# Will this change to a Trainium2 kernel pass its check?

The kernel runs 3 model parts in a row (unet, mamba780, pythia1b) on the 8 cores of one Trainium2 chip. It is written with Tile and Bass and kept as a source tree under src/, which a build step joins into one file. The check builds it, runs it in the instruction-level simulator with the race detector on, and compares the outputs with a reference. The source before the change passes.

## The change

~~~diff
--- a/src/mamba/gates.py
+++ b/src/mamba/gates.py
@@ -3,15 +3,15 @@
 from src.mamba.config import CHUNKS, ORDER, PAIRS, T
 def gate(k, n):
     nc, s = k.nc, k.s
-    done = {(k.pe, 1): [s.wz[:], s.xg[:]], (k.dve, 1): [s.rbc[:], *k.whole(2)], (k.act, 1): [s.gate[:], s.wtmp[:]]}
+    done = {(k.pe, 1): [s.wz[:], s.xg[:]], (k.dve, 1): [s.rbc[:], *k.whole(2)], (k.act, 1): [s.gate[:], s.gtmp[:]]}
     with k.tc.tile_critical(name=f"mamba_gate{n}", done=done):
         for i, c in enumerate(ORDER):
             m = nc.tensor.matmul(k.bank(2 + n % 2, 128, T), lhsT=s.wz[:, c, 128 * n : 128 * n + 128], rhs=s.xg[:, c, :], start=i == 0, stop=i == CHUNKS - 1)
         m.then_inc(k.pe, 1)
         nc.vector.wait_ge(k.pe, 1)
-        nc.vector.tensor_mul(s.wtmp[:], k.bank(2 + n % 2, 128, T), s.rbc[:]).then_inc(k.dve, 1)
+        nc.vector.tensor_mul(s.gtmp[:], k.bank(2 + n % 2, 128, T), s.rbc[:]).then_inc(k.dve, 1)
         nc.scalar.wait_ge(k.dve, 1)
-        nc.scalar.activation(s.gate[:, n, :], s.wtmp[:], FN.Silu).then_inc(k.act, 1)
+        nc.scalar.activation(s.gate[:, n, :], s.gtmp[:], FN.Silu).then_inc(k.act, 1)
 def grams(k):
     nc, s = k.nc, k.s
     with k.tc.tile_critical(name="mamba_grams", done={(k.pe, 1): [s.bcall[:]], (k.act, 1): [s.gt[:], *k.whole(0)], (k.act, 2): [s.spare[:], s.mhalf[:]]}):
--- a/src/mamba/plan.py
+++ b/src/mamba/plan.py
@@ -46,6 +46,7 @@
     ("ss24all", "act", 31392, (8, 24), F32),
     ("y1t", "act", 31488, (24, 192), BF),
     ("r24", "act", 31872, (24, 2), F32),
+    ("gtmp", "act", 31936, (128, 384), F32),
     ("dx", "act", 27648, (128, 2, 768), BF),
     ("mm", "act", 30720, (128, 2, 768), BF),
     ("wtmp", "act", 33792, (128, 384), F32),
--- a/src/mamba/project.py
+++ b/src/mamba/project.py
@@ -84,14 +84,13 @@
     a.wait_ge(k.dve, 26)
     a.activation(s.gate24[:], s.gate24[:], FN.Silu).then_inc(k.act, 1)
     silu(2)
-    ahead(k, FN.Exp, 2).then_inc(k.act, 1)
 def project(k, loads, rows):
     s = k.s
     x = [getattr(s, f"xf{n}")[:] for n in range(5)]
     with exchange.opened(k, [rows[0], s.bcall[:]], 2) as cc:
         exchange.piece(cc, 0, rows)
         done = {(k.pe, 24): [*x, s.sel5[:], s.wu[:], s.wz[:], s.wdb[:], s.dtap[:], s.btap[:], s.ones[:], s.identf[:], s.u[:], s.ub[:], s.sq[:], s.rt[:], s.xg[:], *k.whole(*range(8))],
-                (k.act, 15): [s.bcl[:]], (k.act, 20): [*x, s.spare[:], s.act3[:], s.gate24[:], s.dtv[:], s.sq[:], s.rbc[:], s.dtc[:], s.mhalf[:], *k.whole(0, 2, 7)],
+                (k.act, 15): [s.bcl[:]], (k.act, 19): [*x, s.spare[:], s.act3[:], s.gate24[:], s.dtv[:], s.sq[:], s.rbc[:], s.dtc[:], s.mhalf[:], *k.whole(0, 2, 7)],
                 (k.dve, 26): [*x, s.xg[:], s.gamf[:], s.u[:], s.ub[:], s.rem[:], s.run[:], s.parts[:], s.hi[:], s.rt[:], s.rbc[:], s.gate24[:], s.ones96[:], s.dtc[:], *k.whole(0, 4, 5, 6, 7)],
                 (k.pool, 1): [s.rt[:], s.mhalf[:]]}
         with k.tc.tile_critical(name="mamba_project", done=done):
--- a/src/mamba/tail.py
+++ b/src/mamba/tail.py
@@ -1,4 +1,5 @@
 from src.common import stream
+from src.common.tables import ahead
 from src.common.turn import turn
 from src.common.types import FN, OP
 from src.common.vectors import G_O
@@ -8,7 +9,7 @@
     nc, s = k.nc, k.s
     t, v, a = nc.tensor, nc.vector, nc.scalar
     every = [s.parts[:], s.pexp[:], s.act3[:], s.vdt[:], s.dtt[:], s.g24[:], s.ex24[:], s.m24[:], s.q24[:], s.ones[:], s.ident[:]]
-    done = {(k.pe, 8): [*every, s.bcall[:], s.nsel[:], s.negmask[:], s.dtv[:], s.identf[:], *k.whole(0, 2, 4, 5, 6)], (k.act, 1): [s.ex24[:], *k.whole(4)],
+    done = {(k.pe, 8): [*every, s.bcall[:], s.nsel[:], s.negmask[:], s.dtv[:], s.identf[:], *k.whole(0, 2, 4, 5, 6)], (k.act, 1): [s.ex24[:], s.spare[:], s.mhalf[:], *k.whole(4)],
             (k.dve, 11): [s.mg24[:]], (k.dve, 13): [*every, s.sel[:], s.w24[:], s.gate24[:], s.skipv[:], s.vm[:], s.ss24[:], *k.whole(0, 2, 5, 6)]}
     with k.tc.tile_critical(name="mamba_tail", done=done):
         stream.issue(k, done, loads, depth=4)
@@ -38,6 +39,7 @@
         for n in range(3):
             m = t.matmul(k.bank(6, 1, TAIL, 32), lhsT=s.ones[:, 0:1], rhs=s.q24[:, n, :], start=n == 0, stop=n == 2)
         m.then_inc(k.pe, 1)
+        ahead(k, FN.Exp, 2)
         a.wait_ge(k.pe, 1)
         a.activation(s.ex24[:], k.bank(4, 128, 3 * N), FN.Exp).then_inc(k.act, 1)
         v.tensor_tensor(s.pexp[:], s.parts[0:96, CUT:T].unsqueeze(1).broadcast_to([96, HEADS, TAIL]), s.sel[0:96, :, 0:TAIL], OP.mult).then_inc(k.dve, 1)
--- a/src/pythia/heads.py
+++ b/src/pythia/heads.py
@@ -40,7 +40,7 @@
     turn(k, k.bank(5, 128, B), s.pp[:, 0:S])
     t.wait_ge(k.dve, 11)
     t.matmul(k.bank(5, 128, B, 32), lhsT=s.ones[0:B, :], rhs=s.dg[:], start=True, stop=True).then_inc(k.pe, 1)
-    t.wait_ge(k.dve, 12)
+    t.wait_ge(k.dve, 13)
     for b in range(B):
         for e in range(2):
             m = t.matmul(k.bank(6, 128, 1, B * e + b), lhsT=s.val[:, b, 128 * e : 128 * e + 128], rhs=s.ptk[:, b : b + 1], start=True, stop=True)
@@ -74,12 +74,13 @@
     v.tensor_scalar(s.pp[:, 0 : S + 1], s.pex[:], s.sm[:, 2:3], None, OP.mult).then_inc(k.dve, 1)
     v.wait_ge(k.dve, 10)
     v.tensor_scalar(s.dg[:], s.ident[0:B, 0:B], s.pp[:, S : S + 1], None, OP.mult).then_inc(k.dve, 1)
+    v.wait_ge(k.pe, 7)
+    biased(s.up[:], 7, 0, UP, bu)
     v.wait_ge(k.pe, 8)
     v.tensor_copy(s.ptk[:], k.bank(5, 128, B)).then_inc(k.dve, 1)
     v.tensor_tensor(s.mixf[:], s.qkv[:, 4:6, :], k.bank(5, 128, B, 32).unsqueeze(1).broadcast_to([128, 2, B]), OP.mult).then_inc(k.dve, 1)
-    biased(s.up[:], 7, 0, UP, bu)
     v.wait_ge(k.pe, 9)
-    v.wait_ge(k.dve, 13)
+    v.wait_ge(k.dve, 14)
     v.tensor_tensor(s.mixk[:], s.mixf[:], k.bank(6, 128, 2 * B).rearrange("p (e b) -> p e b", b=B), OP.add).then_inc(k.dve, 1)
 def heads(k):
     nc, s = k.nc, k.s
@@ -94,6 +95,6 @@
         nc.scalar.wait_ge(k.dve, 8)
         nc.scalar.activation(s.pex[:], k.bank(6, B, S + 1), FN.Exp, bias=s.sm[:, 0:1], accum_out=s.sm[:, 1:2]).then_inc(k.act, 1)
         ahead(k, FN.Gelu_apprx_tanh)
-        nc.scalar.wait_ge(k.dve, 14)
+        nc.scalar.wait_ge(k.dve, 12)
         nc.scalar.activation(s.hid[:], s.up[:], FN.Gelu_apprx_tanh).then_inc(k.act, 1)
 
--- a/src/schedule.py
+++ b/src/schedule.py
@@ -33,11 +33,11 @@
 def mamba(k):
     m_pr.project(k, p_loads.hidden(k), proj.rows(k))
     m_in.local_moves(k)
+    gates.gate(k, 0)
     m_tail.tail(k, p_loads.head(k))
     m_out.send_tail(k)
-    gates.gate(k, 0)
+    gates.gate(k, 1)
     p_in.receive(k, m_out.tail)
-    gates.gate(k, 1)
     gates.gate(k, 2)
     gates.grams(k)
 def pythia(k):
~~~

## Review

The change adds tile gtmp at act offset 31936, moves gate 0 and the Exp table load, and reorders the Pythia vector work. Which tiles of src/mamba/plan.py lie across those bytes?

~~~text
$ cat -n src/mamba/plan.py | sed -n '1,80p'
1	from src.common.types import BF, F32
2	TENSORS = [
3	    ("wz", "w_mamba", 0, (128, 12, 384), BF),
4	    ("wmo", "w_mamba", 9216, (128, 24, 192), BF),
5	    ("wu", "w_mamba", 18432, (128, 12, 384), BF),
6	    ("wdt", "w_mamba", 33024, (128, 12, 6), BF),
7	    ("wdb", "w_mamba", 33184, (128, 12, 128), BF),
8	    *[(f"xf{n}", "late", 2560 + 1536 * n, (128, 2, 384), BF) for n in range(5)],
9	    ("mgall0", "late", 0, (128, 8, 384), BF),
10	    ("mgall1", "late", 6144, (128, 8, 384), BF),
11	    ("mgall2", "w_mamba", 0, (128, 8, 384), BF),
12	    ("xg", "act", 0, (128, 12, 384), BF),
13	    ("sel5", "w_unet", 15616, (26, 5, 128), BF),
14	    ("act3", "act", 10752, (128, 3, 384), BF),
15	    ("bcall", "w_unet", 4096, (32, 8, 384), BF),
16	    ("gate", "act", 14592, (128, 3, 384), BF),
17	    ("rbc", "act", 16896, (128, 384), F32),
18	    ("parts", "act", 18432, (128, 384), BF),
19	    ("vdt", "act", 19200, (128, 3, 384), BF),
20	    ("gt", "act", 21504, (128, 768), BF),
21	    *[(f"mloc{n}", "act", 23040 + 768 * n, (128, 384), BF) for n in range(3)],
22	    ("xres", "act", 25344, (128, 3, 192), BF),
23	    *[(f"y1_{n}", "act", 26496 + 384 * n, (128, 192), BF) for n in range(3)],
24	    ("u", "act", 27648, (128, 3, 400), BF),
25	    ("ub", "act", 30048, (128, 400), BF),
26	    ("bcl", "act", 30848, (32, 384), BF),
27	    ("sq", "act", 31648, (128, 4, 384), BF),
28	    ("dtv", "act", 34720, (96, 384), F32),
29	    ("run", "act", 36256, (96, 384), F32),
30	    ("rem", "act", 37792, (96, 384), F32),
31	    ("hi", "act", 39328, (96, 384), BF),
32	    ("rt", "act", 40096, (128, 8), F32),
33	    ("dtt", "act", 40128, (128, 3, 6), F32),
34	    ("pexp", "act", 40224, (96, 6, 24), BF),
35	    ("gate24", "act", 40512, (128, 3, 24), F32),
36	    ("xres24", "late", 10240, (24, 192), BF),
37	    ("ones96", "late", 10624, (96, 384), F32),
38	    ("g24", "act", 27648, (128, 3, 24), BF),
39	    ("ex24", "act", 27808, (128, 3, 6, 24), BF),
40	    ("m24", "act", 28672, (128, 3, 6, 24), BF),
41	    ("w24", "act", 29536, (128, 3, 24), F32),
42	    ("q24", "act", 29824, (128, 3, 24), BF),
43	    ("mg24", "act", 29984, (128, 3, 24), BF),
44	    ("ss24", "act", 30144, (1, 24), F32),
45	    ("mg24all", "act", 30240, (128, 8, 72), BF),
46	    ("ss24all", "act", 31392, (8, 24), F32),
47	    ("y1t", "act", 31488, (24, 192), BF),
48	    ("r24", "act", 31872, (24, 2), F32),
49	    ("dx", "act", 27648, (128, 2, 768), BF),
50	    ("mm", "act", 30720, (128, 2, 768), BF),
51	    ("wtmp", "act", 33792, (128, 384), F32),
52	    ("msq", "act", 35328, (128, 384), BF),
53	    ("ssrow", "act", 36096, (128, 9), F32),
54	    ("ssall", "const", 9504, (128, 8, 9), F32),
55	    ("r2", "act", 36160, (128, 6), F32),
56	]
~~~

The plan lines put gtmp at 31936 plus 384 times 4 bytes, ending at 33472. That lies inside sq (31648 to 34720) and mm (30720 to 33792), clear of r24 (ends 31880) and wtmp (starts 33792). The tail block receives the Exp table load. What does src/mamba/tail.py order on each engine, and which counts does it wait on?

~~~text
$ cat -n src/mamba/tail.py | sed -n '1,80p'
1	from src.common import stream
2	from src.common.turn import turn
3	from src.common.types import FN, OP
4	from src.common.vectors import G_O
5	from src.mamba.config import CUT, HEADS, T, TAIL
6	N = HEADS * TAIL
7	def tail(k, loads):
8	    nc, s = k.nc, k.s
9	    t, v, a = nc.tensor, nc.vector, nc.scalar
10	    every = [s.parts[:], s.pexp[:], s.act3[:], s.vdt[:], s.dtt[:], s.g24[:], s.ex24[:], s.m24[:], s.q24[:], s.ones[:], s.ident[:]]
11	    done = {(k.pe, 8): [*every, s.bcall[:], s.nsel[:], s.negmask[:], s.dtv[:], s.identf[:], *k.whole(0, 2, 4, 5, 6)], (k.act, 1): [s.ex24[:], *k.whole(4)],
12	            (k.dve, 11): [s.mg24[:]], (k.dve, 13): [*every, s.sel[:], s.w24[:], s.gate24[:], s.skipv[:], s.vm[:], s.ss24[:], *k.whole(0, 2, 5, 6)]}
13	    with k.tc.tile_critical(name="mamba_tail", done=done):
14	        stream.issue(k, done, loads, depth=4)
15	        t.wait_ge(k.dve, 1)
16	        for b in range(3):
17	            out = k.bank(4, 128, N, N * b).rearrange("p (h t) -> p h t", h=HEADS)
18	            t.matmul(out, lhsT=s.ones[0:96, :], rhs=s.pexp[:], start=True, stop=False)
19	            m = t.matmul(out, lhsT=s.parts[:, 128 * b : 128 * b + 128], rhs=s.nsel[:].unsqueeze(2).broadcast_to([128, HEADS, TAIL]), start=False, stop=b < 2)
20	        t.matmul(out, lhsT=s.ident[:], rhs=s.negmask[:, 128 - TAIL : 128].unsqueeze(1).broadcast_to([128, HEADS, TAIL]), start=False, stop=True).then_inc(k.pe, 1)
21	        for b in range(3):
22	            m = turn(k, k.bank(6, 128, HEADS, 8 * b), s.dtv[0:HEADS, 128 * b : 128 * b + 128])
23	        m.then_inc(k.pe, 1)
24	        for b in range(3):
25	            for q in range(4):
26	                m = t.matmul(k.bank(3, 128, TAIL, TAIL * b), lhsT=s.bcall[:, q, 128 * b : 128 * b + 128], rhs=s.bcall[:, 4 + q, CUT:T], start=q == 0, stop=q == 3)
27	        m.then_inc(k.pe, 1)
28	        for b in range(3):
29	            for n in range(3):
30	                m = turn(k, k.bank(b, 128, 128, 128 * n), s.act3[:, n, 128 * b : 128 * b + 128])
31	            m.then_inc(k.pe, 1)
32	        t.wait_ge(k.dve, 8)
33	        for h in range(HEADS):
34	            for b in range(3):
35	                m = t.matmul(k.bank(5, 128, TAIL, TAIL * (h // 2))[64 * (h % 2) : 64 * (h % 2) + 64], lhsT=s.vdt[:, b, 64 * h : 64 * h + 64], rhs=s.m24[:, b, h, :], start=b == 0, stop=b == 2)
36	        m.then_inc(k.pe, 1)
37	        t.wait_ge(k.dve, 12)
38	        for n in range(3):
39	            m = t.matmul(k.bank(6, 1, TAIL, 32), lhsT=s.ones[:, 0:1], rhs=s.q24[:, n, :], start=n == 0, stop=n == 2)
40	        m.then_inc(k.pe, 1)
41	        a.wait_ge(k.pe, 1)
42	        a.activation(s.ex24[:], k.bank(4, 128, 3 * N), FN.Exp).then_inc(k.act, 1)
43	        v.tensor_tensor(s.pexp[:], s.parts[0:96, CUT:T].unsqueeze(1).broadcast_to([96, HEADS, TAIL]), s.sel[0:96, :, 0:TAIL], OP.mult).then_inc(k.dve, 1)
44	        v.wait_ge(k.pe, 2)
45	        v.tensor_copy(s.dtt[:], k.bank(6, 128, 24).rearrange("p (b h) -> p b h", h=8)[:, :, 0:HEADS]).then_inc(k.dve, 1)
46	        v.wait_ge(k.pe, 3)
47	        v.tensor_copy(s.g24[:], k.bank(3, 128, 3 * TAIL)).then_inc(k.dve, 1)
48	        v.wait_ge(k.dve, 2)
49	        for b in range(3):
50	            v.wait_ge(k.pe, 4 + b)
51	            v.tensor_tensor(s.vdt[:, b, :].rearrange("p (h e) -> p h e", h=HEADS), k.bank(b, 128, T).rearrange("p (h e) -> p h e", h=HEADS),
52	                            s.dtt[:, b, :].unsqueeze(2).broadcast_to([128, HEADS, 64]), OP.mult).then_inc(k.dve, 1)
53	        v.tensor_tensor(s.w24[:], s.act3[:, :, CUT:T], s.skipv[:].unsqueeze(2).broadcast_to([128, 3, TAIL]), OP.mult).then_inc(k.dve, 1)
54	        v.wait_ge(k.act, 1)
55	        v.wait_ge(k.dve, 3)
56	        v.tensor_tensor(s.m24[:], s.ex24[:], s.g24[:].unsqueeze(2).broadcast_to([128, 3, HEADS, TAIL]), OP.mult).then_inc(k.dve, 1)
57	        v.wait_ge(k.pe, 7)
58	        v.wait_ge(k.dve, 7)
59	        v.tensor_tensor(s.w24[:], s.w24[:], k.bank(5, 128, 3 * TAIL).rearrange("p (n t) -> p n t", n=3), OP.add).then_inc(k.dve, 1)
60	        v.wait_ge(k.dve, 9)
61	        v.tensor_mul(s.w24[:], s.w24[:], s.gate24[:]).then_inc(k.dve, 1)
62	        v.wait_ge(k.dve, 10)
63	        v.tensor_tensor(s.mg24[:], s.w24[:], s.vm[:, G_O : G_O + 3].unsqueeze(2).broadcast_to([128, 3, TAIL]), OP.mult).then_inc(k.dve, 1)
64	        v.tensor_mul(s.q24[:], s.w24[:], s.w24[:]).then_inc(k.dve, 1)
65	        v.wait_ge(k.pe, 8)
66	        v.tensor_copy(s.ss24[:], k.bank(6, 1, TAIL, 32)).then_inc(k.dve, 1)
~~~

The Pythia heads block has its vector order changed. What increments and waits does src/pythia/heads.py hold before the change?

~~~text
$ cat -n src/pythia/heads.py | sed -n '1,80p'
1	from src.common.tables import ahead
2	from src.common.turn import turn
3	from src.common.types import FN, OP, X
4	from src.common.vectors import COLS
5	from src.pythia.config import B, CHUNKS, S, SCALE, UP
6	def tensor_engine(k):
7	    s, t = k.s, k.nc.tensor
8	    def columns(n):
9	        w, e = (s.pq, s.pk, s.pv)[n // 2], n % 2
10	        for c in range(CHUNKS):
11	            m = t.matmul(k.bank(6 if n < 4 else 4, 128, B, B * (n % 4)), lhsT=w[:, c, 128 * e : 128 * e + 128], rhs=s.ha[:, c, :], start=c == 0, stop=c == CHUNKS - 1)
12	        return m
13	    def hidden(tiles):
14	        for n in tiles:
15	            for c in range(CHUNKS):
16	                m = t.matmul(k.bank(7, 128, B, B * n), lhsT=s.pup[:, c, 128 * n : 128 * n + 128], rhs=s.hm[:, c, :], start=c == 0, stop=c == CHUNKS - 1)
17	        return m
18	    for n in range(4):
19	        m = columns(n)
20	    m.then_inc(k.pe, 1)
21	    for n in (4, 5):
22	        m = columns(n)
23	    m.then_inc(k.pe, 1)
24	    t.wait_ge(k.dve, 1)
25	    t.matmul(k.bank(5, 128, 2 * B).rearrange("p (n b) -> p n b", b=B), lhsT=s.pswap[:], rhs=s.qkv[:, 0:4:2, :], start=True, stop=True).then_inc(k.pe, 1)
26	    hidden(range(0, 4)).then_inc(k.pe, 1)
27	    t.wait_ge(k.dve, 4)
28	    for b in range(B):
29	        for e in range(2):
30	            m = t.matmul(k.bank(5, 128, 1, b), lhsT=s.kt[:, e, b, :], rhs=s.qb[:, e, b : b + 1], start=e == 0, stop=e == 1)
31	    m.then_inc(k.pe, 1)
32	    hidden(range(4, 6))
33	    t.wait_ge(k.dve, 6)
34	    for e in range(2):
35	        t.matmul(k.bank(6, B, 1, S), lhsT=s.prod[:, e, :], rhs=s.onesf[:, 0:1], start=e == 0, stop=e == 1)
36	    t.wait_ge(k.dve, 7)
37	    turn(k, k.bank(6, B, S), s.st[:]).then_inc(k.pe, 1)
38	    hidden(range(6, 8)).then_inc(k.pe, 1)
39	    t.wait_ge(k.dve, 10)
40	    turn(k, k.bank(5, 128, B), s.pp[:, 0:S])
41	    t.wait_ge(k.dve, 11)
42	    t.matmul(k.bank(5, 128, B, 32), lhsT=s.ones[0:B, :], rhs=s.dg[:], start=True, stop=True).then_inc(k.pe, 1)
43	    t.wait_ge(k.dve, 12)
44	    for b in range(B):
45	        for e in range(2):
46	            m = t.matmul(k.bank(6, 128, 1, B * e + b), lhsT=s.val[:, b, 128 * e : 128 * e + 128], rhs=s.ptk[:, b : b + 1], start=True, stop=True)
47	    m.then_inc(k.pe, 1)
48	def vector_engine(k):
49	    s, v = k.s, k.nc.vector
50	    bq, bu = COLS["b_q"][0], COLS["b_up"][0]
51	    cos, sin = (s.vp[:, COLS[n][0] : COLS[n][0] + 1] for n in ("cos", "sin"))
52	    turned = s.qkv[:, 0:4:2, :]
53	    def biased(dst, bank, n0, n, b0):
54	        src = k.bank(bank, 128, B * n, B * n0).rearrange("p (n b) -> p n b", b=B)
55	        v.tensor_tensor(dst, src, s.vp[:, b0 : b0 + n].unsqueeze(2).broadcast_to([128, n, B]), OP.add).then_inc(k.dve, 1)
56	    v.wait_ge(k.pe, 1)
57	    biased(s.qkv[:, 0:4, :], 6, 0, 4, bq)
58	    v.wait_ge(k.pe, 3)
59	    v.tensor_scalar(s.rtmp[:], k.bank(5, 128, 2 * B).rearrange("p (n b) -> p n b", b=B), sin, None, OP.mult).then_inc(k.dve, 1)
60	    v.wait_ge(k.dve, 2)
61	    v.scalar_tensor_tensor(turned, turned, cos, s.rtmp[:], OP.mult, OP.add).then_inc(k.dve, 1)
62	    v.wait_ge(k.dve, 3)
63	    v.tensor_scalar(s.qb[:], s.qkv[:, 0:2, :], SCALE, None, OP.mult).then_inc(k.dve, 1)
64	    v.scalar_tensor_tensor(s.prod[:], s.qkv[:, 0:2, :], SCALE, s.qkv[:, 2:4, :], OP.mult, OP.mult).then_inc(k.dve, 1)
65	    v.wait_ge(k.pe, 2)
66	    biased(s.qkv[:, 4:6, :], 4, 0, 2, bq + 4)
67	    v.wait_ge(k.pe, 5)
68	    v.tensor_copy(s.st[:], k.bank(5, 128, B)).then_inc(k.dve, 1)
69	    v.wait_ge(k.pe, 6)
70	    v.reduce_max(s.sm[:, 0:1], k.bank(6, B, S + 1), axis=X, negate=True).then_inc(k.dve, 1)
71	    v.wait_ge(k.act, 1)
72	    v.reciprocal(s.sm[:, 2:3], s.sm[:, 1:2]).then_inc(k.dve, 1)
73	    v.wait_ge(k.dve, 9)
74	    v.tensor_scalar(s.pp[:, 0 : S + 1], s.pex[:], s.sm[:, 2:3], None, OP.mult).then_inc(k.dve, 1)
75	    v.wait_ge(k.dve, 10)
76	    v.tensor_scalar(s.dg[:], s.ident[0:B, 0:B], s.pp[:, S : S + 1], None, OP.mult).then_inc(k.dve, 1)
77	    v.wait_ge(k.pe, 8)
78	    v.tensor_copy(s.ptk[:], k.bank(5, 128, B)).then_inc(k.dve, 1)
79	    v.tensor_tensor(s.mixf[:], s.qkv[:, 4:6, :], k.bank(5, 128, B, 32).unsqueeze(1).broadcast_to([128, 2, B]), OP.mult).then_inc(k.dve, 1)
80	    biased(s.up[:], 7, 0, UP, bu)
~~~

Recounting heads.py: the old vector increments make ptk 12, mixf 13 and up 14, while the change makes up 12, ptk 13 and mixf 14. What do the done entries at the end of src/pythia/heads.py expect of those counts?

~~~text
$ cat -n src/pythia/heads.py | sed -n '80,102p'
80	    biased(s.up[:], 7, 0, UP, bu)
81	    v.wait_ge(k.pe, 9)
82	    v.wait_ge(k.dve, 13)
83	    v.tensor_tensor(s.mixk[:], s.mixf[:], k.bank(6, 128, 2 * B).rearrange("p (e b) -> p e b", b=B), OP.add).then_inc(k.dve, 1)
84	def heads(k):
85	    nc, s = k.nc, k.s
86	    inner = [s.qkv[:], s.qb[:], s.prod[:], s.st[:], s.pp[:], s.dg[:], s.ptk[:], s.ident[:]]
87	    done = {(k.pe, 3): [s.pq[:], s.pk[:], s.pv[:], s.ha[:]], (k.pe, 7): [s.pup[:], s.hm[:]],
88	            (k.pe, 9): [s.pswap[:], s.identf[:], s.ones[:], s.onesf[:], s.kt[:], s.val[:], *inner, *k.whole(5)],
89	            (k.dve, 15): [*inner, s.vp[:], s.rtmp[:], s.sm[:], s.pex[:], s.mixf[:], s.up[:], s.mixk[:], *k.whole(4, 5, 6, 7)],
90	            (k.act, 2): [s.hid[:], s.up[:], s.pex[:], s.sm[:], s.spare[:], s.mhalf[:]]}
91	    with k.tc.tile_critical(name="pythia_heads", done=done):
92	        tensor_engine(k)
93	        vector_engine(k)
94	        nc.scalar.wait_ge(k.dve, 8)
95	        nc.scalar.activation(s.pex[:], k.bank(6, B, S + 1), FN.Exp, bias=s.sm[:, 0:1], accum_out=s.sm[:, 1:2]).then_inc(k.act, 1)
96	        ahead(k, FN.Gelu_apprx_tanh)
97	        nc.scalar.wait_ge(k.dve, 14)
98	        nc.scalar.activation(s.hid[:], s.up[:], FN.Gelu_apprx_tanh).then_inc(k.act, 1)
~~~

The project block is where the Exp table load is dropped. What do the scalar engine after line 80 and the done entries of src/mamba/project.py set?

~~~text
$ cat -n src/mamba/project.py | sed -n '80,112p'
80	    ahead(k, FN.Silu, 1)
81	    a.wait_ge(k.pe, 20)
82	    a.activation(s.bcl[:], k.bank(1, 32, T), FN.Silu).then_inc(k.act, 1)
83	    silu(0), silu(1)
84	    a.wait_ge(k.dve, 26)
85	    a.activation(s.gate24[:], s.gate24[:], FN.Silu).then_inc(k.act, 1)
86	    silu(2)
87	    ahead(k, FN.Exp, 2).then_inc(k.act, 1)
88	def project(k, loads, rows):
89	    s = k.s
90	    x = [getattr(s, f"xf{n}")[:] for n in range(5)]
91	    with exchange.opened(k, [rows[0], s.bcall[:]], 2) as cc:
92	        exchange.piece(cc, 0, rows)
93	        done = {(k.pe, 24): [*x, s.sel5[:], s.wu[:], s.wz[:], s.wdb[:], s.dtap[:], s.btap[:], s.ones[:], s.identf[:], s.u[:], s.ub[:], s.sq[:], s.rt[:], s.xg[:], *k.whole(*range(8))],
94	                (k.act, 15): [s.bcl[:]], (k.act, 20): [*x, s.spare[:], s.act3[:], s.gate24[:], s.dtv[:], s.sq[:], s.rbc[:], s.dtc[:], s.mhalf[:], *k.whole(0, 2, 7)],
95	                (k.dve, 26): [*x, s.xg[:], s.gamf[:], s.u[:], s.ub[:], s.rem[:], s.run[:], s.parts[:], s.hi[:], s.rt[:], s.rbc[:], s.gate24[:], s.ones96[:], s.dtc[:], *k.whole(0, 4, 5, 6, 7)],
96	                (k.pool, 1): [s.rt[:], s.mhalf[:]]}
97	        with k.tc.tile_critical(name="mamba_project", done=done):
98	            stream.issue(k, done, loads, [(k.dve, 10)], depth=4)
99	            tensor_engine(k)
100	            vector_engine(k)
101	            scalar_engine(k)
102	        exchange.piece(cc, 1, (s.bcall[:], s.bcl[:], "R p f -> S p R f", None))
~~~

The change edits the function mamba in src/schedule.py. Which blocks stand before and after it, and in which order?

~~~text
$ cat -n src/schedule.py | sed -n '1,70p'
1	from src import last
2	from src.common import consts, stream, vectors
3	from src.mamba import gates, intake as m_in, loads as m_loads, output as m_out, project as m_pr, ssd, steps, tail as m_tail
4	from src.pythia import cache, heads, intake as p_in, loads as p_loads, output as p_out
5	from src.unet import attention as u_at, conv, intake as u_in, loads as u_loads, proj, qkv as u_qkv
6	def run(k):
7	    with k.tc.manual_schedule():
8	        unet(k)
9	        mamba(k)
10	        pythia(k)
11	def unet(k):
12	    stream.start(k, u_loads.start(k), vectors.residues(k), u_loads.first(k))
13	    consts.first(k)
14	    consts.second(k)
15	    k.read_index()
16	    stream.vectors(k, "unet_biases", vectors.heads(k))
17	    u_in.intake(k)
18	    vectors.rest_of_residues(k)
19	    conv.first(k, u_loads.conv0(k), consts.third)
20	    stream.vectors(k, "mamba_vectors", vectors.mamba(k))
21	    vectors.turn_heads(k)
22	    conv.second(k, u_loads.conv1(k, p_loads.queries(k)))
23	    stream.vectors(k, "pythia_vectors", vectors.pythia(k))
24	    u_qkv.project(k, m_loads.steps(k))
25	    u_at.attend(k, m_loads.gate(k, p_loads.keys(k)))
26	    vectors.turn_mamba(k)
27	    steps.prepare(k)
28	    vectors.turn_pythia(k)
29	    m_in.prepare(k)
30	    proj.output(k, m_loads.output(k))
31	    m_pr.taps(k)
32	    cache.turn_keys(k, 0, 12, (4, 5, 6, 7))
33	def mamba(k):
34	    m_pr.project(k, p_loads.hidden(k), proj.rows(k))
35	    m_in.local_moves(k)
36	    m_tail.tail(k, p_loads.head(k))
37	    m_out.send_tail(k)
38	    gates.gate(k, 0)
39	    p_in.receive(k, m_out.tail)
40	    gates.gate(k, 1)
41	    gates.gate(k, 2)
42	    gates.grams(k)
43	def pythia(k):
44	    p_in.norm(k, p_loads.values(k))
45	    k.nc.sync.dma_start(out=k.o[0][:, :], in_=k.y0d[:, 0:1280])
46	    ssd.mix(k, p_loads.down(k))
47	    heads.heads(k)
48	    p_in.residual(k)
49	    last.last(k)
~~~

Where are place, bank, whole, ahead, issue and opened defined in src/?

~~~text
$ grep -rnE 'def (place|bank|whole|ahead|issue|opened|piece|local_moves|receive|send_tail|head|hidden|turn|stream|grams)\b' src
src/mamba/gates.py:15:def grams(k):
src/mamba/intake.py:16:def local_moves(k):
src/mamba/output.py:6:def send_tail(k):
src/pythia/intake.py:9:def receive(k, make):
src/pythia/loads.py:9:def hidden(k):
src/pythia/loads.py:12:def head(k):
src/pythia/heads.py:13:    def hidden(tiles):
src/common/turn.py:2:def turn(k, out, src):
src/common/kit.py:15:    def bank(self, b, rows=128, cols=512, at=0):
src/common/kit.py:18:    def whole(self, *numbers):
src/common/arena.py:18:def place(nc, plans):
src/common/stream.py:2:def issue(k, done, loads, gate=(), depth=3):
src/common/tables.py:1:def ahead(k, function, n=0):
src/common/vectors.py:27:def head(s, name):
src/common/exchange.py:5:def opened(k, outs, pieces, paced=False):
src/common/exchange.py:19:def piece(cc, n, move, form="repeat"):
src/build.py:181:    def place(name):
~~~

The definitions grep pointed to src/common/kit.py lines 15 and 18 for bank and whole. How many banks does one number in whole cover, and what are k.pe, k.dve and k.act?

~~~text
$ cat -n src/common/kit.py | sed -n '1,50p'
1	import concourse.bass as bass
2	import numpy as np
3	class Kit:
4	    def __init__(self, tc, ins, outs, s, banks):
5	        self.tc, self.nc, self.i, self.o, self.s, self.banks = tc, tc.nc, ins, outs, s, banks
6	        self.pe, self.act, self.dve, self.pool = (tc.alloc_semaphore(n) for n in ("pe", "act", "dve", "pool"))
7	        self.ring = [tc.alloc_semaphore(f"load{n}") for n in range(16)]
8	        self.small = [tc.alloc_semaphore(f"small{n}") for n in range(9)]
9	        table = np.array([[1.0 - r % 2, r % 2] for r in range(8)], np.float32)
10	        self.halves = tc.nc.inline_tensor(table, name="half_of_pair")
11	    def read_index(self):
12	        nc = self.nc
13	        self.pid = nc.s_assert_within(nc.sync.partition_id(), 0, 7)
14	        self.pair = nc.s_assert_within((self.pid >> 1) * 64 + 1024, 1024, 1216)
15	    def bank(self, b, rows=128, cols=512, at=0):
16	        tensor, first = self.banks[b]
17	        return tensor[0:rows, first + at : first + at + cols]
18	    def whole(self, *numbers):
19	        return list({id(self.banks[b][0]): self.banks[b][0][:] for b in numbers}.values())
20	    def own(self, ap, n):
21	        cut = bass.ds(self.pid * n, n)
22	        return ap[cut] if ap.ndim == 1 else ap[:, cut]
23	    def low(self):
24	        return bass.ds(self.nc.s_assert_within(self.pid * 32 + 3072, 3072, 3296), 32)
25	    def own_row(self):
26	        return bass.ds(self.pid, 1)
27	    def shared(self, ap):
28	        cut = bass.ds(self.pair, 64)
29	        return ap[cut] if ap.ndim == 1 else ap[:, cut]
~~~

The definitions grep pointed to src/common/arena.py line 18 for place. Does it reject overlapping tensors or place them raw?

~~~text
$ cat -n src/common/arena.py | sed -n '1,60p'
1	from types import SimpleNamespace
2	from src.common.types import BF, F32, P
3	TOTAL = 212480
4	ZONES = {
5	    "w_unet": (0, 34560),
6	    "w_mamba": (34560, 36256),
7	    "w_pythia": (70816, 77824),
8	    "late": (148640, 12288),
9	    "const": (160928, 10752),
10	    "act": (171680, 40800),
11	}
12	SIZE = {BF: 2, F32: 4}
13	def width(shape, dtype):
14	    n = SIZE[dtype]
15	    for d in shape[1:]:
16	        n *= d
17	    return n
18	def place(nc, plans):
19	    nc.alloc_sbuf_tensor("slab_head", [P, 8], F32)
20	    base = nc.sbuf_base + (-nc.sbuf_base) % 128
21	    nc.alloc_sbuf_tensor("slab", [P, (TOTAL + 128) // 4], F32)
22	    s = SimpleNamespace()
23	    for name, zone, offset, shape, dtype in (row for plan in plans for row in plan):
24	        start, size = ZONES[zone]
25	        assert offset % 32 == 0 and offset + width(shape, dtype) <= size, (name, offset, width(shape, dtype), size)
26	        setattr(s, name, nc.alloc_sbuf_tensor_at(name, list(shape), dtype, offset=base + start + offset))
27	    return s
28	def banks(nc):
29	    out = []
30	    for b in (0, 2):
31	        pair = nc.alloc_psum_tensor(f"bank{b}", [P, 1024], F32)
32	        out += [(pair, 0), (pair, 512)]
33	    return out + [(nc.alloc_psum_tensor(f"bank{b}", [P, 512], F32), 0) for b in range(4, 8)]
~~~

The definitions grep pointed to src/common/tables.py line 1 for ahead. What memory does the call read and write for each value of n?

~~~text
$ cat -n src/common/tables.py | sed -n '1,20p'
1	def ahead(k, function, n=0):
2	    return k.nc.scalar.activation(k.s.spare[:, n : n + 1], k.s.mhalf[:], function)
~~~

The definitions grep pointed to src/mamba/gates.py for grams, and the diff edits gate in the same file. Which banks, tiles and tables do gate and grams use in the source before the change?

~~~text
$ cat -n src/mamba/gates.py | sed -n '1,50p'
1	from src.common.tables import ahead
2	from src.common.types import FN
3	from src.mamba.config import CHUNKS, ORDER, PAIRS, T
4	def gate(k, n):
5	    nc, s = k.nc, k.s
6	    done = {(k.pe, 1): [s.wz[:], s.xg[:]], (k.dve, 1): [s.rbc[:], *k.whole(2)], (k.act, 1): [s.gate[:], s.wtmp[:]]}
7	    with k.tc.tile_critical(name=f"mamba_gate{n}", done=done):
8	        for i, c in enumerate(ORDER):
9	            m = nc.tensor.matmul(k.bank(2 + n % 2, 128, T), lhsT=s.wz[:, c, 128 * n : 128 * n + 128], rhs=s.xg[:, c, :], start=i == 0, stop=i == CHUNKS - 1)
10	        m.then_inc(k.pe, 1)
11	        nc.vector.wait_ge(k.pe, 1)
12	        nc.vector.tensor_mul(s.wtmp[:], k.bank(2 + n % 2, 128, T), s.rbc[:]).then_inc(k.dve, 1)
13	        nc.scalar.wait_ge(k.dve, 1)
14	        nc.scalar.activation(s.gate[:, n, :], s.wtmp[:], FN.Silu).then_inc(k.act, 1)
15	def grams(k):
16	    nc, s = k.nc, k.s
17	    with k.tc.tile_critical(name="mamba_grams", done={(k.pe, 1): [s.bcall[:]], (k.act, 1): [s.gt[:], *k.whole(0)], (k.act, 2): [s.spare[:], s.mhalf[:]]}):
18	        for b, at, n in PAIRS:
19	            for q in range(4):
20	                m = nc.tensor.matmul(k.bank(0, 128, n, at), lhsT=s.bcall[:, q, 128 * b : 128 * b + 128], rhs=s.bcall[:, 4 + q, T - n : T], start=q == 0, stop=q == 3)
21	        m.then_inc(k.pe, 1)
22	        nc.scalar.wait_ge(k.pe, 1)
23	        nc.scalar.copy(s.gt[:], k.bank(0, 128, 768)).then_inc(k.act, 1)
24	        ahead(k, FN.Exp, 3).then_inc(k.act, 1)
~~~

The schedule lines put ssd.mix after the gates. Which done entries and waits does src/mamba/ssd.py hold for mm, which now shares bytes with gtmp, and for gate?

~~~text
$ cat -n src/mamba/ssd.py | sed -n '1,80p'
1	from src.common import exchange, stream
2	from src.common.types import FN, OP
3	from src.common.vectors import G_O
4	from src.mamba.config import HEADS, PAIRS, T
5	D, Y, SS = (1, 2, 4, 6, 8, 10), (3, 5, 7, 9, 12, 13), (11, 14, 15)
6	E, SQ = (1, 2, 3, 4, 6, 7), (5, 8, 9)
7	MM, W = (1, 2, 3, 4, 8, 9), (5, 10, 13)
8	def tensor_engine(k):
9	    s, t = k.s, k.nc.tensor
10	    def d(h):
11	        if h >= 2:
12	            t.wait_ge(k.act, E[h - 2])
13	        for b, at, n in PAIRS:
14	            out = k.bank(2 * (h % 2), 128, n, at)
15	            t.matmul(out, lhsT=s.sel[:, h, :], rhs=s.parts[:, T - n : T], start=True, stop=False)
16	            t.matmul(out, lhsT=s.parts[:, 128 * b : 128 * b + 128], rhs=s.nsel[:, h : h + 1].broadcast_to([128, n]), start=False, stop=False)
17	            m = t.matmul(k.bank(2 * (h % 2), 128, 128, at), lhsT=s.ident[:], rhs=s.negmask[:], start=False, stop=True)
18	        m.then_inc(k.pe, 1)
19	    def y(h):
20	        t.wait_ge(k.dve, MM[h])
21	        for i, (b, at, n) in enumerate(sorted(PAIRS)):
22	            m = t.matmul(k.bank(4 + h // 2 % 2, 128, n, T - n)[64 * (h % 2) : 64 * (h % 2) + 64], lhsT=s.vdt[:, b, 64 * h : 64 * h + 64], rhs=s.mm[:, h % 2, at : at + n],
23	                         start=i == 0, stop=i == 2)
24	        m.then_inc(k.pe, 1)
25	    def ss(a):
26	        t.wait_ge(k.act, SQ[a])
27	        for tt in range(3):
28	            m = t.matmul(k.bank(6, 128, 1, 3 * a + tt), lhsT=s.msq[:, 128 * tt : 128 * tt + 128], rhs=s.ones[:, 0:1], start=True, stop=True)
29	        m.then_inc(k.pe, 1)
30	    d(0), d(1), y(0), d(2), y(1), d(3), y(2), d(4), y(3), d(5), ss(0), y(4), y(5), ss(1), ss(2)
31	def scalar_engine(k):
32	    s, a = k.s, k.nc.scalar
33	    def exp(h):
34	        a.wait_ge(k.pe, D[h])
35	        if h >= 2:
36	            a.wait_ge(k.dve, MM[h - 2])
37	        a.activation(s.dx[:, h % 2, :], k.bank(2 * (h % 2), 128, 768), FN.Exp).then_inc(k.act, 1)
38	    def square(n):
39	        a.wait_ge(k.dve, W[n] + 1)
40	        if n:
41	            a.wait_ge(k.pe, SS[n - 1])
42	        a.activation(s.msq[:], s.wtmp[:], FN.Square).then_inc(k.act, 1)
43	    exp(0), exp(1), exp(2), exp(3), square(0), exp(4), exp(5), square(1), square(2)
44	def vector_engine(k):
45	    s, v = k.s, k.nc.vector
46	    def mm(h):
47	        v.wait_ge(k.act, E[h])
48	        if h >= 2:
49	            v.wait_ge(k.pe, Y[h - 2])
50	        v.tensor_mul(s.mm[:, h % 2, :], s.dx[:, h % 2, :], s.gt[:]).then_inc(k.dve, 1)
51	    def tile(n):
52	        v.wait_ge(k.pe, Y[2 * n + 1])
53	        if n:
54	            v.wait_ge(k.act, SQ[n - 1])
55	            v.wait_ge(k.dve, W[n - 1] + 2)
56	        v.scalar_tensor_tensor(s.wtmp[:], s.act3[:, n, :], s.skipv[:, n : n + 1], k.bank(4 + n % 2, 128, T), OP.mult, OP.add).then_inc(k.dve, 1)
57	        v.wait_ge(k.dve, W[n])
58	        v.tensor_mul(s.wtmp[:], s.wtmp[:], s.gate[:, n, :]).then_inc(k.dve, 1)
59	        v.wait_ge(k.dve, W[n] + 1)
60	        v.tensor_scalar(getattr(s, f"mloc{n}")[:], s.wtmp[:], s.vm[:, G_O + n : G_O + n + 1], None, OP.mult).then_inc(k.dve, 1)
61	    mm(0), mm(1), mm(2), mm(3), tile(0), mm(4), mm(5), tile(1), tile(2)
62	    v.wait_ge(k.pe, SS[2])
63	    v.tensor_copy(s.ssrow[:], k.bank(6, 128, 9)).then_inc(k.dve, 1)
64	def mix(k, loads):
65	    s = k.s
66	    dst = [s.mgall0, s.mgall1, s.mgall2, s.ssall]
67	    src = [s.mloc0, s.mloc1, s.mloc2, s.ssrow]
68	    with exchange.opened(k, [d[:] for d in dst], 4) as cc:
69	        inner = [s.dx[:], s.mm[:], s.wtmp[:], s.msq[:]]
70	        done = {(k.pe, 15): [*inner, s.sel[:], s.nsel[:], s.parts[:], s.ident[:], s.negmask[:], s.vdt[:], s.ones[:]], (k.act, 9): [*inner, *k.whole(0, 2)],
71	                (k.dve, 16): [*inner, s.gt[:], s.act3[:], s.skipv[:], s.gate[:], s.vm[:], s.ssrow[:], *k.whole(4, 5, 6)]}
72	        for n in range(3):
73	            done[(k.dve, W[n] + 2)] = [src[n][:]]
74	        with k.tc.tile_critical(name="mamba_mix", done=done):
75	            stream.issue(k, done, loads, [(k.pe, 1)])
76	            tensor_engine(k)
77	            scalar_engine(k)
78	            vector_engine(k)
79	        exchange.gather(k, cc, [(d[:], x[:], "R p f -> S p R f", None) for d, x in zip(dst, src)])
~~~

ssd.py lists mm and gate at lines 69 to 71.

## Verdict

1. The change moves gate 0 before the tail and gate 1 before receive, gives the gates gtmp, moves the Exp table load, and advances up in heads.
2. Memory: gtmp covers act 31936 to 33472. The former wtmp (33792 to 35328) met dtv (34720), which the tail reads; gtmp does not. It meets sq, listed at pe 24 and act 19 (project.py 93, 94), and mm, listed in ssd.py 69 to 71. r24 ends at 31880, below gtmp.
3. Banks: gate 0 uses bank 2, gate 1 bank 3, and the tail both. kit.py 18 and arena.py 30 make them one tensor, listed at dve 1 in the gate and at pe 8 and dve 13 in the tail.
4. Counts: project now makes 19 scalar increments, as listed. The tail's table load precedes ex24 on the same engine, so act 1 covers spare and mhalf.
5. Heads, the weightiest risk: up becomes 12, ptk 13, mixf 14, mixk 15. The waits 12, 13 and 14 match. pe 7 follows the last write to bank 7 (heads.py 38). PE reaches 7 and 8 after dve 7 and 11, so no cycle appears.
6. The library's own code and src/build.py were not read, a small open risk.

Forecast: passes.

## The check

~~~text
tile_stack_unet_mamba780_pythia1b.py: 41 modules, 1609 lines
Relative error of output 0 in the simulator: 3.061e-03
Relative error of output 1 in the simulator: 4.608e-03
Relative error of output 2 in the simulator: 5.429e-03
1 passed
~~~

## What the pass rests on

The check gave a pass for the changed kernel, as the forecast answer said. The buffer choice to test is the offset of gtmp in src/mamba/plan.py, which keeps gate 0 off the bytes of dtv until the tail has read them. Does the kernel fail when gtmp lies at 33792, where wtmp lies, and in which kind of failure?

Gate 0 now runs between the project section, which writes dtv, and the tail, which transposes dtv at tail.py line 22. The offset 31936 keeps gtmp off dtv. At 33792 gtmp ends at 33792 plus 1536, which is 35328, and so covers 608 bytes of dtv from 34720 on. The vector engine's multiply in gate 0 should then overwrite the first columns of dtv, and the tail's transposes should read bytes last written through gtmp. A bad read is likely rather than a data race.

~~~diff
--- a/src/mamba/plan.py
+++ b/src/mamba/plan.py
@@ -46,7 +46,7 @@
     ("ss24all", "act", 31392, (8, 24), F32),
     ("y1t", "act", 31488, (24, 192), BF),
     ("r24", "act", 31872, (24, 2), F32),
-    ("gtmp", "act", 31936, (128, 384), F32),
+    ("gtmp", "act", 33792, (128, 384), F32),
     ("dx", "act", 27648, (128, 2, 768), BF),
     ("mm", "act", 30720, (128, 2, 768), BF),
     ("wtmp", "act", 33792, (128, 384), F32),
~~~

The simulator should stop at the tensor engine's transpose of dtv at src/mamba/tail.py, after the nsel matmuls, likely with a message naming dtv as potentially conflicting with gtmp.

~~~text
tile_stack_unet_mamba780_pythia1b.py: 41 modules, 1609 lines
E   concourse.bass_interp.WorkerFailure: Worker process crashed during simulation: 1 (exit code 1), 2 (exit code 1), 3 (exit code 1), 4 (exit code 1), 5 (exit code 1), 6 (exit code 1), 7 (exit code 1), 8 (exit code 1)
E   Worker 1 raised RuntimeError: Attempt to read data for sbuf tensor timed_kernel/dtv_211 (id: 125) accessed memory that's potentially conflicting with
E     - timed_kernel/gtmp_232 (debug: Some(OpDebugInfo(OpDebugInfoData { op_name: None, tensorizer_id: None, filename: Some("tile_stack_unet_mamba780_pythia1b.py"), lineno: Some(1427), bass_funcname: Some("common_arena__place"), kernel_name: Some("test_tile_stack_unet_mamba780_pythia1b:timed_kernel"), 
E    [len(self.mem_ids) = 194]
E   caused by RuntimeError: in instruction I-2054: OpDebugInfo(OpDebugInfoData { op_name: None, tensorizer_id: None, filename: Some("tile_stack_unet_mamba780_pythia1b.py"), lineno: Some(136), bass_funcname: Some("common_turn__turn"), kernel_name: Some("test_tile_stack_unet_mamba780_pythia1b:timed_kernel"), 
E   (The other workers' errors are in this exception's `raised`, and on stderr.)
1 failed
~~~

## Why

In the changed src/schedule.py, gate 0 stands between project, whose done entries list dtv, and the tail, which transposes dtv (line 22 of the tail.py listing). The gate's scratch tile gtmp covers act bytes 31936 to 33472, while dtv starts at 34720, so the gate's multiply leaves dtv intact. With only the offset moved to 33792, gtmp reached 35328, and the run stopped in common_turn__turn: a read of dtv was potentially conflicting with gtmp. This bears out the offset; the runs do not isolate the new counts in src/pythia/heads.py, the moved Exp activation or the earlier gate 1. In both passing versions no gate scratch was written over dtv before the tail transposed it, because the gates followed the tail or gtmp lay elsewhere; in the failing version gate 0's scratch covered part of dtv first.

Read before the verdict: src/mamba/plan.py:1-80, src/mamba/tail.py:1-80, src/pythia/heads.py:1-80, src/pythia/heads.py:80-102, src/mamba/project.py:80-112, src/schedule.py:1-70, src/common/kit.py:1-50, src/common/arena.py:1-60, src/common/tables.py:1-20, src/mamba/gates.py:1-50, src/mamba/ssd.py:1-80.
